# Will this change to a Trainium2 kernel pass its check?

The kernel runs 3 model parts in a row (bertl, mixerl, mpt1b) on the 8 cores of one Trainium2 chip. It is written with Tile and Bass and kept as a source tree under src/, which a build step joins into one file. The check builds it, runs it in the instruction-level simulator with the race detector on, and compares the outputs with a reference. The source before the change passes.

## The change

~~~diff
--- a/src/bertl/attention.py
+++ b/src/bertl/attention.py
@@ -1,55 +1,48 @@
+from itertools import chain
 from src.bertl import inproj, probs, scores
 from src.common.order import run, weave
 from src.common.section import Section
-def _uses(k, s, names, pairs):
-    names = names + [n for n in sorted(k.used, key=str) if isinstance(n, str)]
-    pairs = sorted({*pairs, *(n for n in k.used if not isinstance(n, str))})
-    k.used.clear()
-    for line in (s.pe, s.act, s.dve, s.pool):
-        if line.n:
-            s.ends(line.last(), *(k.a[n] for n in names), *(k.a.pairs[i] for i in pairs))
-def columns_early(k):
+def columns(k):
     nc, a, s = k.nc, k.a, k.s
     out = a.bank(7)[:, :22]
     s.dve.wait(s.pe.mark(nc.tensor.matmul(out, lhsT=a["vecs0"][:], rhs=a["ident"][:22, :22], start=True, stop=True)))
     k.free[7] = s.dve.mark(nc.vector.tensor_copy(out=a["cols0"][:], in_=out))
     s.act.wait(k.free[7])
-QK = ["q0", "q1", "kk", "k0", "k1"]
-def head0(k):
-    with Section(k, "head0") as s:
-        for j in range(3):
-            inproj.flip_tile(k, j)
-        columns_early(k)
-        run(inproj.queries_keys(k, 0, 0))
-        for j in range(3, 5):
-            inproj.flip_tile(k, j)
-        run(inproj.queries_keys(k, 0, 320))
-        _uses(k, s, [f"x{j}" for j in range(5)] + ["xT0", "ident", "wq", "wk", "cols0", "vecs0", "q0", "kk"], range(4))
-def head1(k):
-    with Section(k, "head1") as s:
-        scores.split(k, 0)
-        other = scores.both(k, 0, ((0, 4), (4, 1)))
-        for j in range(5, 8):
-            inproj.flip_tile(k, j, dve=False)
-            run(other, 2)
-        weave(inproj.queries_keys(k, 1, 0), other, 2)
-        for j in range(8, 10):
-            inproj.flip_tile(k, j, dve=False)
-            run(other, 2)
-        weave(inproj.queries_keys(k, 1, 320), other, 2)
-        scores.split(k, 1)
-        run(other)
-        other = scores.both(k, 1, ((0, 1), (1, 4)))
-        for b in range(2):
-            weave(inproj.values(k, b), other, 2)
-        run(other)
-        names = [f"x{j}" for j in range(5, 10)] + ["xT0", "xT1", "ident", "wq", "wk", "wv", "cols0", "v", "bv", "nm", "part"]
-        _uses(k, s, names + QK, range(4))
-def mix(k, chunk):
-    if k.mixing is None:
-        k.mixing = probs.pipeline(k)
-    with Section(k, f"mix{chunk}") as s:
-        while next(k.mixing) < chunk:
+def project(k):
+    flips = lambda tiles, dve: chain(*(inproj.flip_tile(k, j, dve) for j in tiles))
+    run(flips(range(3), True))
+    columns(k)
+    run(inproj.queries_keys(k, 0, 0, dve=True))
+    run(flips((3, 4), True))
+    run(inproj.queries_keys(k, 0, 320, dve=True))
+    other = scores.both(k, 0, ((0, 4), (4, 1)))
+    weave(flips((5, 6, 7), False), other)
+    weave(inproj.queries_keys(k, 1, 0), other)
+    weave(flips((8, 9), False), other)
+    run(other)
+    scores.rows(k)
+    last = inproj.queries_keys(k, 1, 320)
+    run(last, 3)
+    scores.rows(k)
+    run(last)
+    other = scores.both(k, 1, ((0, 1), (1, 4)))
+    weave(inproj.values(k, 0), other)
+    scores.rows(k)
+    weave(inproj.values(k, 1), other, 2)
+    run(other)
+    scores.rows(k)
+def attention(k):
+    a = k.a
+    with Section(k, "attention") as s:
+        project(k)
+        steps = probs.pipeline(k)
+        while next(steps) < 2:
             pass
-        _uses(k, s, [], [])
+        s.ends(s.dve.last(), a["mixA"])
+        run(steps)
+        names = [f"x{j}" for j in range(10)] + [f"p{i}" for i in range(4)]
+        names += ["xT0", "xT1", "ident", "wq", "wk", "wv", "vecs0", "cols0", "q0", "q1", "k0", "k1", "v", "bv", "nm", "part", "ls", "rec"]
+        for line in (s.pe, s.act, s.dve):
+            s.ends(line.last(), *(a[n] for n in names), *a.pairs)
+        s.ends(s.dve.last(), a["mixB"])
 
--- a/src/bertl/inproj.py
+++ b/src/bertl/inproj.py
@@ -21,21 +21,35 @@
             s.act.wait(full)
             k.free[i] = s.act.mark(nc.scalar.copy(out=dst, in_=src))
         k.xt_ready[j].append(k.free[i])
+        yield
 def turn(k):
     k.turns += 1
     return 4 + k.turns % 2
-def queries_keys(k, b, c0):
+def queries_keys(k, b, c0, dve=False):
     nc, a, s = k.nc, k.a, k.s
-    for w, bias, out in (("wq", "b_q", "q0"), ("wk", "b_k", "kk")):
+    cols = slice(b * 640 + c0, b * 640 + c0 + 320)
+    for w, bias, out in (("wq", "b_q", "q"), ("wk", "b_k", "k")):
         i = turn(k)
         bank = a.bank(i)[:, :320]
         s.pe.wait(k.free[i], *(m for j in range(5 if c0 else 3) for m in k.xt_ready[5 * b + j]))
         for n in range(8):
             mm = nc.tensor.matmul(bank, lhsT=a[w][:, n, :], rhs=a[f"xT{b}"][:, n, c0 : c0 + 320], start=n == 0, stop=n == 7)
-        s.act.wait(s.pe.mark(mm))
-        col = a["cols0"][:, COL[bias] : COL[bias] + 1]
-        k.free[i] = s.act.mark(nc.scalar.activation(out=a[out][:, b * 640 + c0 : b * 640 + c0 + 320], in_=bank, func=ACT.Identity, bias=col))
-        k.qk_ready[b] = k.free[i]
+            if n in (2, 5):
+                yield
+        full = s.pe.mark(mm)
+        for h in range(2):
+            hp = slice(64 * h, 64 * h + 64)
+            col = a["cols0"][hp, COL[bias] : COL[bias] + 1]
+            line = s.dve if h and dve else s.act
+            line.wait(full)
+            if h and dve:
+                inst = nc.vector.tensor_scalar(out=a[out + "1"][hp, cols], in0=bank[hp], scalar1=col, scalar2=None, op0=ALU.add)
+            else:
+                inst = nc.scalar.activation(out=a[f"{out}{h}"][hp, cols], in_=bank[hp], func=ACT.Identity, bias=col)
+            k.qk_ready[b, h] = line.mark(inst)
+        if dve:
+            s.pe.wait(k.qk_ready[b, 0])
+        k.free[i] = k.qk_ready[b, 1]
         yield
 def values(k, b):
     nc, a, s = k.nc, k.a, k.s
--- a/src/bertl/plan.py
+++ b/src/bertl/plan.py
@@ -26,9 +26,8 @@
     "wv": (154112, (128, 8, 128), BF, 0, 0),
     "q0": (156160, (128, 1280), BF, 0, 1),
     "q1": (158720, (128, 1280), BF, 0, 1),
-    "kk": (161280, (128, 1280), BF, 0, 1),
-    "k0": (163840, (128, 1280), BF, 0, 1),
-    "k1": (166400, (128, 1280), BF, 0, 1),
+    "k0": (161280, (128, 1280), BF, 0, 1),
+    "k1": (163840, (128, 1280), BF, 0, 1),
     "v": (168960, (128, 10, 256), BF, 0, 1),
     "nm": (174080, (128, 10, 128), BF, 0, 1),
     "mixA": (176640, (128, 8, 96), BF, 0, 1),
--- a/src/bertl/probs.py
+++ b/src/bertl/probs.py
@@ -15,7 +15,6 @@
     s.act.wait(s.pe.mark(mm), k.p_free[slot])
     e = s.act.mark(nc.scalar.activation(out=a[f"p{slot}"][:, :, :w], in_=a.pairs[i][:, :, :w], func=ACT.Exp, scale=0.125))
     k.free[2 * i] = k.free[2 * i + 1] = e
-    k.used |= {f"p{slot}", i, "q0", "q1", "k0", "k1"}
     return e, slot
 def add(k, c, r, e, slot):
     nc, a, s = k.nc, k.a, k.s
@@ -26,17 +25,21 @@
         lhsT = a["v"][:, 5 * b + r, 128 * h : 128 * h + 128]
         mm = nc.tensor.matmul(a.bank(bank + h)[:, :w], lhsT=lhsT, rhs=a[f"p{slot}"][:, h, :w], start=r == 0, stop=r == 4)
     k.p_free[slot] = k.summed = s.pe.mark(mm)
-    k.used |= {f"p{slot}", bank // 2, "v"}
 def divide(k, c):
     nc, a, s = k.nc, k.a, k.s
     _, _, n, group, m0, _ = CHUNKS[c]
     w, bank = n * 128, 4 + 2 * (c % 2)
-    b0, b1, ls, rec = a.bank(bank)[:, :w], a.bank(bank + 1)[:, :w], a["ls"][:64, :w], a["rec"][:, :w]
+    b0, b1, ls, rec = a.bank(bank)[:, :w], a.bank(bank + 1)[:, :w], a["ls"][:, :w], a["rec"][:, :w]
     s.act.wait(k.summed, k.rec_free)
-    s.act.wait(s.act.mark(nc.scalar.activation(out=ls, in_=b0[64:128], func=ACT.Ln)))
-    e = s.act.mark(nc.scalar.activation(out=rec[0:64], in_=ls, func=ACT.Exp, scale=-1.0))
+    m = s.act.mark(nc.scalar.activation(out=ls[0:64], in_=b0[64:128], func=ACT.Ln))
     s.dve.wait(k.summed, k.rec_free)
-    m = s.dve.mark(nc.vector.reciprocal(out=rec[64:128], in_=b1[0:64]))
+    if c < 2:
+        s.act.wait(m)
+        e = s.act.mark(nc.scalar.activation(out=rec[0:64], in_=ls[0:64], func=ACT.Exp, scale=-1.0))
+        m = s.dve.mark(nc.vector.reciprocal(out=rec[64:128], in_=b1[0:64]))
+    else:
+        s.act.wait(s.act.mark(nc.scalar.activation(out=ls[64:128], in_=b1[0:64], func=ACT.Ln)))
+        m = e = s.act.mark(nc.scalar.activation(out=rec, in_=ls, func=ACT.Exp, scale=-1.0))
     view = "p (j s q) -> p j s q"
     out = a["mix" + group][:].rearrange("p s (j q) -> p j s q", q=16)[:, m0 : m0 + n]
     for h, src, wait in ((1, b1, m), (0, b0, e)):
@@ -44,7 +47,6 @@
         s.dve.wait(wait)
         i0, i1 = (x[hp].rearrange(view, s=8, q=16) for x in (src, rec))
         k.free[bank + h] = k.rec_free = s.dve.mark(nc.vector.tensor_tensor(out=out[hp], in0=i0, in1=i1, op=ALU.mult))
-    k.used |= {bank // 2, "ls", "rec", "mix" + group}
 def pipeline(k):
     steps = [(c, r) for c in range(len(CHUNKS)) for r in range(5)]
     made, due, done = [], {}, -1
--- a/src/bertl/scores.py
+++ b/src/bertl/scores.py
@@ -1,22 +1,17 @@
+from src.bertl.inproj import turn
 from src.common.ctx import ALU, AX
-def split(k, b):
-    a, g, s = k.a, k.nc.gpsimd, k.s
-    c = slice(b * 640, (b + 1) * 640)
-    s.pool.wait(k.qk_ready[b])
-    for out, src in ((a["k0"][0:64, c], a["kk"][0:64, c]), (a["k1"][64:128, c], a["kk"][64:128, c]), (a["q1"][:, c], a["q0"][:, c])):
-        k.split_ready[b] = s.pool.mark(g.tensor_copy(out=out, in_=src))
-        s.pool.wait(k.split_ready[b])
 def maxima(k, b, i0, n):
-    nc, a = k.nc, k.a
+    nc, a, s = k.nc, k.a, k.s
     tiles = slice(5 * b + i0, 5 * b + i0 + n)
     keys = b * 640
     for i in range(n + 1):
         for h in range(2):
-            s, hp, bank = k.s, slice(64 * h, 64 * h + 64), a.bank(6 + h)
-            s.pe.wait(k.free[6 + h], k.qk_ready[b])
+            bank = a.bank(6 + h)
+            s.pe.wait(k.free[6 + h], k.qk_ready[b, h])
             for t in range(n) if i == n else (i,):
-                lhsT = a["q0"][hp, (5 * b + i0 + t) * 128 : (5 * b + i0 + t + 1) * 128]
-                out, rhs = (bank, a["kk"][hp, keys : keys + 512]) if i < n else (bank[:, t * 128 : (t + 1) * 128], a["kk"][hp, keys + 512 : keys + 640])
+                lhsT = a[f"q{h}"][:, (5 * b + i0 + t) * 128 : (5 * b + i0 + t + 1) * 128]
+                kh = a[f"k{h}"]
+                out, rhs = (bank, kh[:, keys : keys + 512]) if i < n else (bank[:, t * 128 : (t + 1) * 128], kh[:, keys + 512 : keys + 640])
                 mm = nc.tensor.matmul(out, lhsT=lhsT, rhs=rhs, start=True, stop=True)
             s.dve.wait(s.pe.mark(mm))
             if i < n:
@@ -25,19 +20,21 @@
                 out, src = a["part"][:, tiles, 1 - h, 1], bank[:, : n * 128].rearrange("p (t r) -> p t r", t=n)
             k.free[6 + h] = s.dve.mark(nc.vector.tensor_reduce(out=out, in_=src, axis=AX.X, op=ALU.max))
             yield
-    s = k.s
     s.dve.wait(k.free[6], k.free[7])
     dst = a["nm"][:, tiles, :].rearrange("p t (h z) -> p t h z", h=2)[:, :, :, 0]
     neg = s.dve.mark(nc.vector.tensor_reduce(out=dst, in_=a["part"][:, tiles], axis=AX.X, op=ALU.max, negate=True))
-    s.pe.wait(neg)
+    k.rows_due.append((b, i0, n, neg))
+def rows(k):
+    nc, a, s = k.nc, k.a, k.s
+    b, i0, n, neg = k.rows_due.pop(0)
+    i = turn(k)
+    s.pe.wait(k.free[i], neg)
     for t in range(n):
-        mm = nc.tensor.matmul(a.bank(6)[:, t * 128 : (t + 1) * 128], lhsT=a["nm"][:, 5 * b + i0 + t, :], rhs=a["ident"][:], start=True, stop=True)
-    s.act.wait(s.pe.mark(mm), k.split_ready[b])
+        mm = nc.tensor.matmul(a.bank(i)[:, t * 128 : (t + 1) * 128], lhsT=a["nm"][:, 5 * b + i0 + t, :], rhs=a["ident"][:], start=True, stop=True)
+    s.act.wait(s.pe.mark(mm))
     cols = slice((5 * b + i0) * 128, (5 * b + i0 + n) * 128)
-    nc.scalar.copy(out=a["q0"][64:65, cols], in_=a.bank(6)[64:65, : n * 128])
-    k.free[6] = s.act.mark(nc.scalar.copy(out=a["q1"][0:1, cols], in_=a.bank(6)[0:1, : n * 128]))
-    k.row_ready[b] = k.free[6]
-    yield
+    nc.scalar.copy(out=a["q0"][64:65, cols], in_=a.bank(i)[64:65, : n * 128])
+    k.free[i] = k.row_ready[b] = s.act.mark(nc.scalar.copy(out=a["q1"][0:1, cols], in_=a.bank(i)[0:1, : n * 128]))
 def both(k, b, parts):
     for i0, n in parts:
         yield from maxima(k, b, i0, n)
--- a/src/common/consts.py
+++ b/src/common/consts.py
@@ -8,8 +8,11 @@
         i = s.pool.mark(nc.gpsimd.affine_select(
             out=a["ident"][:], in_=a["ident"][:], compare_op=ALU.not_equal, fill=1.0, base=0, pattern=[[-1, 128]], channel_multiplier=1,
         ))
-        k0, k1 = a["k0"], a["k1"]
-        for ap, value in ((a["nm"][:], 0.0), (a["v"][:], 1.0), (k0[64:128], 0.0), (k1[0:64], 0.0), (k0[64:65], 1.0), (k1[0:1], 1.0)):
+        q0, q1, k0, k1 = (a[n] for n in ("q0", "q1", "k0", "k1"))
+        for ap, value in (
+            (q0[64:128], 0.0), (q1[0:64], 0.0), (k0[64:128], 0.0), (k1[0:64], 0.0), (k0[64:65], 1.0), (k1[0:1], 1.0),
+            (a["nm"][:], 0.0), (a["v"][:], 1.0),
+        ):
             zeros = s.pool.mark(nc.gpsimd.memset(ap, value))
             s.pool.wait(zeros)
         nc.vector.memset(a["ones"][:], 1.0)
@@ -23,7 +26,7 @@
             for j in range(tiles):
                 m = s.dve.mark(nc.vector.tensor_copy(out=a[name][:, j, 16 * j : 16 * j + 16], in_=a["s16"][:]))
         s.ends(m, *(a[n] for n in ("ident", "ones", "s16", "selA", "selB")))
-        s.ends(zeros, *(a[n] for n in ("nm", "v", "k0", "k1")))
+        s.ends(zeros, q0, q1, k0, k1, a["nm"], a["v"])
 def columns(k, vecs, cols, bank):
     nc, a = k.nc, k.a
     at = a[vecs].shape[0]
--- a/src/common/ctx.py
+++ b/src/common/ctx.py
@@ -12,7 +12,6 @@
         self.free = [None] * 8
         self.turns = self.pair_turn = self.p_turn = self.unit = 0
         self.p_free = [None] * 4
-        self.used = set()
-        self.xt_ready, self.qk_ready, self.v_ready, self.split_ready, self.row_ready = {}, {}, {}, {}, {}
-        self.mixing = self.summed = self.rec_free = None
+        self.xt_ready, self.qk_ready, self.v_ready, self.row_ready, self.rows_due = {}, {}, {}, {}, []
+        self.summed = self.rec_free = None
 
--- a/src/schedule.py
+++ b/src/schedule.py
@@ -1,4 +1,5 @@
-from src.bertl import attention, rows
+from src.bertl import rows
+from src.bertl.attention import attention
 from src.bertl import config as bertl
 from src.bertl import loads as bertl_loads
 from src.bertl import plan as bertl_plan
@@ -51,13 +52,10 @@
 def first_link(k):
     a = k.a
     with Link(k, "attention", 4, [a[n][:] for n in ("recvA", "recvB", "allxA0", "allxA1")]) as link:
-        attention.head0(k)
-        attention.head1(k)
         rows.residual(k)
         rows.biases(k)
-        attention.mix(k, 2)
+        attention(k)
         link.scatter(a["recvA"][:], a["mixA"][:], "R p S t -> S p R t")
-        attention.mix(k, 3)
         k.nc.scalar.preload_act_table_set("gelu_apprx_tanh_and_others")
         link.scatter(a["recvB"][:], a["mixB"][:], "R p S t -> S p R t")
         rows.out_proj(k, "A")
~~~

## Review

The diff merges the sections head0, head1 and mix into one section called attention and removes the tile kk. What do the Section class of src/common/section.py, ends and mark do with waits, counts and tile releases?

~~~text
$ cat -n src/common/section.py | sed -n '1,45p'
1	class Line:
2	    def __init__(self, section, eng, sem):
3	        self.section, self.eng, self.sem, self.n, self.seen = section, eng, sem, 0, {}
4	    def mark(self, inst):
5	        inst.then_inc(self.sem, 1)
6	        self.n += 1
7	        return self, self.n
8	    def wait(self, *marks):
9	        for m in marks:
10	            if m is not None and m[0].section is self.section and self.seen.get(m[0], 0) < m[1]:
11	                self.eng.wait_ge(m[0].sem, m[1])
12	                self.seen[m[0]] = m[1]
13	    def last(self):
14	        return (self, self.n) if self.n else None
15	class Sems:
16	    def __init__(self, tc):
17	        names = ("pe", "act", "dve", "pool")
18	        self.sets = [{n: tc.alloc_semaphore(f"{n}_{i}") for n in names} for i in range(3)]
19	        self.turn = 0
20	    def take(self):
21	        self.turn += 1
22	        return self.sets[self.turn % len(self.sets)]
23	class Section:
24	    def __init__(self, k, name):
25	        self.k, self.name = k, name
26	    def __enter__(self):
27	        nc, sems = self.k.nc, self.k.sems.take()
28	        self.pe = Line(self, nc.tensor, sems["pe"])
29	        self.act = Line(self, nc.scalar, sems["act"])
30	        self.dve = Line(self, nc.vector, sems["dve"])
31	        self.pool = Line(self, nc.gpsimd, sems["pool"])
32	        self.done = {}
33	        self.k.s = self
34	        self.guard = self.k.tc.tile_critical(name=self.name, done=self.done)
35	        self.guard.__enter__()
36	        return self
37	    def ends(self, mark, *tensors):
38	        if mark[0].section is self:
39	            self.done.setdefault((mark[0].sem, mark[1]), []).extend(t[:] for t in tensors)
40	    def __exit__(self, *exc):
41	        if exc[0] is None:
42	            for line in (self.pe, self.act, self.dve, self.pool):
43	                if line.n:
44	                    self.done.setdefault((line.sem, line.n), [])
45	        return self.guard.__exit__(*exc)
~~~

Line.mark makes its instruction add one to the semaphore of its line, and Section.ends lists tensors under a semaphore count. Hazards so far: tensors absent from ends, counts of reused semaphore sets, and banks shared by the merged parts. Section.__enter__ opens tile_critical with a done dictionary. Do the pages in docs/ describe what tile_critical orders for the tensors in done, at the start and at the end?

~~~text
$ grep -rnE 'tile_critical|done=' docs
(library or docs, not printed)
~~~

With the old attention.py, which tensors and lines did head0, head1 and mix give to ends, and how do the old parts follow each other?

~~~text
$ cat -n src/bertl/attention.py | sed -n '1,54p'
1	from src.bertl import inproj, probs, scores
2	from src.common.order import run, weave
3	from src.common.section import Section
4	def _uses(k, s, names, pairs):
5	    names = names + [n for n in sorted(k.used, key=str) if isinstance(n, str)]
6	    pairs = sorted({*pairs, *(n for n in k.used if not isinstance(n, str))})
7	    k.used.clear()
8	    for line in (s.pe, s.act, s.dve, s.pool):
9	        if line.n:
10	            s.ends(line.last(), *(k.a[n] for n in names), *(k.a.pairs[i] for i in pairs))
11	def columns_early(k):
12	    nc, a, s = k.nc, k.a, k.s
13	    out = a.bank(7)[:, :22]
14	    s.dve.wait(s.pe.mark(nc.tensor.matmul(out, lhsT=a["vecs0"][:], rhs=a["ident"][:22, :22], start=True, stop=True)))
15	    k.free[7] = s.dve.mark(nc.vector.tensor_copy(out=a["cols0"][:], in_=out))
16	    s.act.wait(k.free[7])
17	QK = ["q0", "q1", "kk", "k0", "k1"]
18	def head0(k):
19	    with Section(k, "head0") as s:
20	        for j in range(3):
21	            inproj.flip_tile(k, j)
22	        columns_early(k)
23	        run(inproj.queries_keys(k, 0, 0))
24	        for j in range(3, 5):
25	            inproj.flip_tile(k, j)
26	        run(inproj.queries_keys(k, 0, 320))
27	        _uses(k, s, [f"x{j}" for j in range(5)] + ["xT0", "ident", "wq", "wk", "cols0", "vecs0", "q0", "kk"], range(4))
28	def head1(k):
29	    with Section(k, "head1") as s:
30	        scores.split(k, 0)
31	        other = scores.both(k, 0, ((0, 4), (4, 1)))
32	        for j in range(5, 8):
33	            inproj.flip_tile(k, j, dve=False)
34	            run(other, 2)
35	        weave(inproj.queries_keys(k, 1, 0), other, 2)
36	        for j in range(8, 10):
37	            inproj.flip_tile(k, j, dve=False)
38	            run(other, 2)
39	        weave(inproj.queries_keys(k, 1, 320), other, 2)
40	        scores.split(k, 1)
41	        run(other)
42	        other = scores.both(k, 1, ((0, 1), (1, 4)))
43	        for b in range(2):
44	            weave(inproj.values(k, b), other, 2)
45	        run(other)
46	        names = [f"x{j}" for j in range(5, 10)] + ["xT0", "xT1", "ident", "wq", "wk", "wv", "cols0", "v", "bv", "nm", "part"]
47	        _uses(k, s, names + QK, range(4))
48	def mix(k, chunk):
49	    if k.mixing is None:
50	        k.mixing = probs.pipeline(k)
51	    with Section(k, f"mix{chunk}") as s:
52	        while next(k.mixing) < chunk:
53	            pass
54	        _uses(k, s, [], [])
~~~

Which bytes and which phases do the rows of src/bertl/plan.py hold, above all q0, q1, kk, k0, k1, ls, rec, p0 to p3 and the mixes?

~~~text
$ cat -n src/bertl/plan.py | sed -n '1,61p'
1	from src.common.ctx import BF, F32
2	PLAN = {
3	    "part": (4384, (128, 10, 2, 2), F32, 0, 1),
4	    "bv": (4544, (128, 128), BF, 0, 0),
5	    "wo": (34816, (128, 8, 1024), BF, 0, 1),
6	    "hi": (34816, (96, 1024), BF, 2, 3),
7	    "lo": (36864, (96, 1024), BF, 2, 3),
8	    "hidB": (38912, (128, 4, 4, 128), BF, 3, 4),
9	    "wu": (51200, (128, 8, 512), BF, 0, 3),
10	    "wd": (59392, (128, 4, 1024), BF, 0, 4),
11	    "recvA": (86016, (128, 8, 96), BF, 0, 1),
12	    "recvB": (87552, (128, 8, 64), BF, 0, 1),
13	    "y0B": (86016, (64, 1024), BF, 4, 4),
14	    "allxA0": (88576, (128, 8, 8, 48), BF, 0, 2),
15	    "allxA1": (94720, (128, 8, 8, 48), BF, 0, 2),
16	    "allxB": (100864, (128, 8, 8, 64), BF, 1, 3),
17	    "xT0": (129536, (128, 8, 640), BF, 0, 0),
18	    "xT1": (139776, (128, 8, 640), BF, 0, 0),
19	    "s": (133632, (128, 1024), F32, 1, 2),
20	    "t": (137728, (128, 1024), F32, 1, 4),
21	    "s2": (141824, (128, 1024), F32, 1, 4),
22	    "x1TA": (145920, (128, 2, 8, 48), BF, 1, 1),
23	    "t2": (145920, (128, 1024), F32, 2, 4),
24	    "wq": (150016, (128, 8, 128), BF, 0, 0),
25	    "wk": (152064, (128, 8, 128), BF, 0, 0),
26	    "wv": (154112, (128, 8, 128), BF, 0, 0),
27	    "q0": (156160, (128, 1280), BF, 0, 1),
28	    "q1": (158720, (128, 1280), BF, 0, 1),
29	    "kk": (161280, (128, 1280), BF, 0, 1),
30	    "k0": (163840, (128, 1280), BF, 0, 1),
31	    "k1": (166400, (128, 1280), BF, 0, 1),
32	    "v": (168960, (128, 10, 256), BF, 0, 1),
33	    "nm": (174080, (128, 10, 128), BF, 0, 1),
34	    "mixA": (176640, (128, 8, 96), BF, 0, 1),
35	    "mixB": (178176, (128, 8, 64), BF, 0, 1),
36	    "xbA": (183808, (96, 1024), F32, 0, 1),
37	    "xbB": (187904, (64, 1024), F32, 0, 1),
38	    "xoA": (192000, (96, 1024), BF, 0, 0),
39	    "xoB": (194048, (64, 1024), BF, 0, 0),
40	    "nrmB": (192000, (64, 1024), BF, 1, 2),
41	    "nrmA": (196096, (96, 1024), BF, 1, 1),
42	    "r_bab": (198144, (96, 1024), F32, 0, 2),
43	    "x1TB": (202240, (128, 8, 64), BF, 2, 2),
44	    "hidA0": (203264, (128, 4, 3, 128), BF, 2, 2),
45	    "hidA1": (206336, (128, 4, 3, 128), BF, 2, 2),
46	    "y0A": (209408, (96, 1024), BF, 2, 4),
47	}
48	for _i, _n in enumerate(("bo", "ga", "ba", "gm", "bm", "bd")):
49	    PLAN["r_" + _n] = (67584 + 2048 * _i, (96, 1024), BF, 0, 4 if _n in ("gm", "bm") else 2)
50	for _i in range(4):
51	    PLAN[f"p{_i}"] = (109056 + 2048 * _i, (128, 2, 512), BF, 1, 1)
52	PLAN["ls"] = (117248, (128, 512), F32, 1, 1)
53	PLAN["rec"] = (119296, (128, 512), F32, 1, 1)
54	for _j in range(10):
55	    PLAN[f"x{_j}"] = (109056 + 2048 * _j, (128, 1024), BF, 0, 0)
56	for _j in range(6):
57	    PLAN[f"part{_j}"] = (109056 + 2048 * _j, (128, 1024), BF, 2, 3)
58	    PLAN[f"rp{_j}"] = (121344 + 2048 * _j, (128, 1024), BF, 1, 3)
59	for _j in range(4):
60	    PLAN[f"part{6 + _j}"] = (43008 + 2048 * _j, (128, 1024), BF, 3, 4)
61	    PLAN[f"rp{6 + _j}"] = (100864 + 2048 * _j, (128, 1024), BF, 4, 4)
~~~

The diff turns flip_tile in src/bertl/inproj.py into a generator and gives queries_keys, already a generator, a dve argument. Which waits and banks does flip_tile use, and what does values do with the same banks?

~~~text
$ cat -n src/bertl/inproj.py | sed -n '1,58p'
1	from src.bertl.config import COL
2	from src.common.ctx import ACT, ALU
3	def flip_tile(k, j, dve=True):
4	    nc, a, s = k.nc, k.a, k.s
5	    x, out = a[f"x{j}"], a[f"xT{j // 5}"]
6	    c = slice(j % 5 * 128, (j % 5 + 1) * 128)
7	    k.xt_ready[j] = []
8	    for half in range(2):
9	        i = 2 * (j % 2) + half
10	        bank = a.bank(i)
11	        s.pe.wait(k.free[i])
12	        for n in range(4):
13	            f = 4 * half + n
14	            mm = nc.tensor.matmul(bank[:, n * 128 : (n + 1) * 128], lhsT=x[:, f::8], rhs=a["ident"][:], start=True, stop=True)
15	        full = s.pe.mark(mm)
16	        src, dst = bank.rearrange("p (n t) -> p n t", n=4), out[:, 4 * half : 4 * half + 4, c]
17	        if half and dve:
18	            s.dve.wait(full)
19	            k.free[i] = s.dve.mark(nc.vector.tensor_copy(out=dst, in_=src))
20	        else:
21	            s.act.wait(full)
22	            k.free[i] = s.act.mark(nc.scalar.copy(out=dst, in_=src))
23	        k.xt_ready[j].append(k.free[i])
24	def turn(k):
25	    k.turns += 1
26	    return 4 + k.turns % 2
27	def queries_keys(k, b, c0):
28	    nc, a, s = k.nc, k.a, k.s
29	    for w, bias, out in (("wq", "b_q", "q0"), ("wk", "b_k", "kk")):
30	        i = turn(k)
31	        bank = a.bank(i)[:, :320]
32	        s.pe.wait(k.free[i], *(m for j in range(5 if c0 else 3) for m in k.xt_ready[5 * b + j]))
33	        for n in range(8):
34	            mm = nc.tensor.matmul(bank, lhsT=a[w][:, n, :], rhs=a[f"xT{b}"][:, n, c0 : c0 + 320], start=n == 0, stop=n == 7)
35	        s.act.wait(s.pe.mark(mm))
36	        col = a["cols0"][:, COL[bias] : COL[bias] + 1]
37	        k.free[i] = s.act.mark(nc.scalar.activation(out=a[out][:, b * 640 + c0 : b * 640 + c0 + 320], in_=bank, func=ACT.Identity, bias=col))
38	        k.qk_ready[b] = k.free[i]
39	        yield
40	def values(k, b):
41	    nc, a, s = k.nc, k.a, k.s
42	    for t0, n in ((0, 4), (4, 1)):
43	        i = turn(k)
44	        bank = a.bank(i)
45	        s.pe.wait(k.free[i], *(m for j in range(5) for m in k.xt_ready[5 * b + j]))
46	        for t in range(n):
47	            for f in range(8):
48	                lhsT = a[f"xT{b}"][:, f, (t0 + t) * 128 : (t0 + t + 1) * 128]
49	                mm = nc.tensor.matmul(bank[:, t * 128 : (t + 1) * 128], lhsT=lhsT, rhs=a["wv"][:, f, :], start=f == 0, stop=f == 7)
50	            if t < n - 1:
51	                yield
52	        s.dve.wait(s.pe.mark(mm))
53	        src = bank[:, : n * 128].rearrange("p (t h e) -> p t h e", t=n, h=2)
54	        bias = a["bv"][:].rearrange("p (h e) -> p h e", h=2).unsqueeze(1).broadcast_to([128, n, 2, 64])
55	        dst = a["v"][:, 5 * b + t0 : 5 * b + t0 + n, :].rearrange("p t (x e) -> p t x e", x=4)[:, :, 0:4:3, :]
56	        k.free[i] = s.dve.mark(nc.vector.tensor_tensor(out=dst, in0=src, in1=bias, op=ALU.add))
57	        k.v_ready[b] = k.free[i]
58	        yield
~~~

The diff changes divide in src/bertl/probs.py so that chunks from 2 on use ls on 128 rows. Which banks, waits and slots do score, add, divide and pipeline use, and when does pipeline yield?

~~~text
$ cat -n src/bertl/probs.py | sed -n '1,62p'
1	from src.common.ctx import ACT, ALU
2	LAG = 2
3	CHUNKS = ((0, 0, 3, "A", 0, 2), (0, 3, 2, "A", 3, 1), (1, 0, 1, "A", 5, 0), (1, 1, 4, "B", 0, 0))
4	def score(k, c, r):
5	    nc, a, s = k.nc, k.a, k.s
6	    b, t0, n = CHUNKS[c][:3]
7	    w = n * 128
8	    cols = slice((5 * b + t0) * 128, (5 * b + t0 + n) * 128)
9	    keys = slice((5 * b + r) * 128, (5 * b + r + 1) * 128)
10	    i = k.pair_turn = (k.pair_turn + 1) % 2
11	    slot = k.p_turn = (k.p_turn + 1) % 4
12	    s.pe.wait(k.free[2 * i], k.row_ready[b])
13	    for h in range(2):
14	        mm = nc.tensor.matmul(a.pairs[i][:, h, :w], lhsT=a[f"k{h}"][:, keys], rhs=a[f"q{h}"][:, cols], start=True, stop=True)
15	    s.act.wait(s.pe.mark(mm), k.p_free[slot])
16	    e = s.act.mark(nc.scalar.activation(out=a[f"p{slot}"][:, :, :w], in_=a.pairs[i][:, :, :w], func=ACT.Exp, scale=0.125))
17	    k.free[2 * i] = k.free[2 * i + 1] = e
18	    k.used |= {f"p{slot}", i, "q0", "q1", "k0", "k1"}
19	    return e, slot
20	def add(k, c, r, e, slot):
21	    nc, a, s = k.nc, k.a, k.s
22	    b, _, n = CHUNKS[c][:3]
23	    w, bank = n * 128, 4 + 2 * (c % 2)
24	    s.pe.wait(e, k.free[bank], k.free[bank + 1], k.v_ready[b])
25	    for h in range(2):
26	        lhsT = a["v"][:, 5 * b + r, 128 * h : 128 * h + 128]
27	        mm = nc.tensor.matmul(a.bank(bank + h)[:, :w], lhsT=lhsT, rhs=a[f"p{slot}"][:, h, :w], start=r == 0, stop=r == 4)
28	    k.p_free[slot] = k.summed = s.pe.mark(mm)
29	    k.used |= {f"p{slot}", bank // 2, "v"}
30	def divide(k, c):
31	    nc, a, s = k.nc, k.a, k.s
32	    _, _, n, group, m0, _ = CHUNKS[c]
33	    w, bank = n * 128, 4 + 2 * (c % 2)
34	    b0, b1, ls, rec = a.bank(bank)[:, :w], a.bank(bank + 1)[:, :w], a["ls"][:64, :w], a["rec"][:, :w]
35	    s.act.wait(k.summed, k.rec_free)
36	    s.act.wait(s.act.mark(nc.scalar.activation(out=ls, in_=b0[64:128], func=ACT.Ln)))
37	    e = s.act.mark(nc.scalar.activation(out=rec[0:64], in_=ls, func=ACT.Exp, scale=-1.0))
38	    s.dve.wait(k.summed, k.rec_free)
39	    m = s.dve.mark(nc.vector.reciprocal(out=rec[64:128], in_=b1[0:64]))
40	    view = "p (j s q) -> p j s q"
41	    out = a["mix" + group][:].rearrange("p s (j q) -> p j s q", q=16)[:, m0 : m0 + n]
42	    for h, src, wait in ((1, b1, m), (0, b0, e)):
43	        hp = slice(64 * h, 64 * h + 64)
44	        s.dve.wait(wait)
45	        i0, i1 = (x[hp].rearrange(view, s=8, q=16) for x in (src, rec))
46	        k.free[bank + h] = k.rec_free = s.dve.mark(nc.vector.tensor_tensor(out=out[hp], in0=i0, in1=i1, op=ALU.mult))
47	    k.used |= {bank // 2, "ls", "rec", "mix" + group}
48	def pipeline(k):
49	    steps = [(c, r) for c in range(len(CHUNKS)) for r in range(5)]
50	    made, due, done = [], {}, -1
51	    for i in range(len(steps) + LAG):
52	        if i < len(steps):
53	            made.append(score(k, *steps[i]))
54	        if i >= LAG:
55	            c, r = steps[i - LAG]
56	            add(k, c, r, *made[i - LAG])
57	            if r == 4:
58	                due[i + CHUNKS[c][5]] = c
59	        if i in due:
60	            done = due[i]
61	            divide(k, done)
62	        yield done
~~~

Those lines showed: p0 to p3, ls and rec lie on the bytes of x0 to x5; the DVE writes cols0 in columns and now also reads it in queries_keys, where it waits on the PE mark full. The docs search pointed to docs/trainium-docs/programming-models/02-tile.md from line 118. What orders accesses within one engine and at entry there, and how do counts start?

~~~text
$ cat -n docs/trainium-docs/programming-models/02-tile.md | sed -n '116,170p'
(library or docs, not printed)
~~~

The Tile page showed that Tile puts no waits between the instructions of one tile_critical body, also on a single engine; that with done= a listed value is counted from entry, the count of the listed semaphore at that point being added to the body's own wait_ge on it; and that with done= tensors given common bytes by alloc_sbuf_tensor_at under unlike names are ordered as aliases outside bodies and at their edges. The same search pointed to docs/trainium-docs/engines/02-vector-engine.md line 355, on an ordering between two instructions that Tile leaves out inside a critical section. Does that page say whether a DVE instruction sees the write of the DVE instruction before it, for example in a scalar operand?

~~~text
$ cat -n docs/trainium-docs/engines/02-vector-engine.md | sed -n '325,375p'
(library or docs, not printed)
~~~

The vector page, line 325, warns that on trn2, in the default relaxed ordering, a DVE instruction can read stale data of the DVE instruction right before it when no semaphore stands between them. Open still is the DVE write and read of cols0 on one engine. Do the pages in docs/ say whether the detector reports an unwaited same-engine pair, or takes a held instruction as ordered?

~~~text
$ grep -rnE 'unwaited|[Hh]eld instruction|is held|not held|reads? stale|read-after-write|race detector (reports|treats|takes|orders|counts|does)' docs
(library or docs, not printed)
~~~

The docs search pointed to docs/trainium-docs/engines/04-gpsimd-engine.md line 145, where the race detector reports an unwaited pair. Which pair is that, and does the text reach other engines than the Pool?

~~~text
$ cat -n docs/trainium-docs/engines/04-gpsimd-engine.md | sed -n '134,148p'
(library or docs, not printed)
~~~

The Pool page, lines 137 to 145, showed that the simulator's race detector reports a Pool instruction that reads, with no wait, partitions which another Q7 core wrote in the Pool instruction before it; lines 333 to 354 of the vector page define held, and what they have the detector report is the hang. For the cols0 pair a passing example would weigh, and src/ may hold orderings of the DVE with itself. Which lines of src/ make the DVE wait, and does one of them make it wait for the mark of the cols0 copy, free[7], outside maxima?

~~~text
$ grep -rnE 'dve\.wait\(|cols0|free\[7\]' src
src/bertl/inproj.py:18:            s.dve.wait(full)
src/bertl/inproj.py:36:        col = a["cols0"][:, COL[bias] : COL[bias] + 1]
src/bertl/inproj.py:52:        s.dve.wait(s.pe.mark(mm))
src/bertl/probs.py:38:    s.dve.wait(k.summed, k.rec_free)
src/bertl/probs.py:44:        s.dve.wait(wait)
src/bertl/rows.py:30:            s.dve.wait(full)
src/bertl/rows.py:45:        marks = flip_rows(k, a["nrm" + g][:], rows, pair, out, a["cols0"], COL["g_a"], COL["b_a"])
src/bertl/rows.py:47:            s.ends(m, x1T, a.pairs[pair], a["cols0"])
src/bertl/rows.py:60:            s.dve.wait(hi)
src/bertl/rows.py:94:                s.dve.wait(s.dve.mark(nc.vector.tensor_tensor(out=x, in0=src, in1=x, op=ALU.add)))
src/bertl/attention.py:14:    s.dve.wait(s.pe.mark(nc.tensor.matmul(out, lhsT=a["vecs0"][:], rhs=a["ident"][:22, :22], start=True, stop=True)))
src/bertl/attention.py:15:    k.free[7] = s.dve.mark(nc.vector.tensor_copy(out=a["cols0"][:], in_=out))
src/bertl/attention.py:16:    s.act.wait(k.free[7])
src/bertl/attention.py:27:        _uses(k, s, [f"x{j}" for j in range(5)] + ["xT0", "ident", "wq", "wk", "cols0", "vecs0", "q0", "kk"], range(4))
src/bertl/attention.py:46:        names = [f"x{j}" for j in range(5, 10)] + ["xT0", "xT1", "ident", "wq", "wk", "wv", "cols0", "v", "bv", "nm", "part"]
src/bertl/scores.py:21:            s.dve.wait(s.pe.mark(mm))
src/bertl/scores.py:29:    s.dve.wait(k.free[6], k.free[7])
src/schedule.py:41:    cols, col = ("cols0", bertl.COL["b_up"]) if layer == "bertl" else ("cols1", mixerl.COL["b_c0up"])
src/common/consts.py:18:        s.dve.wait(i)
src/common/consts.py:21:        s.dve.wait(r, z2)
src/common/consts.py:33:        s.dve.wait(m)
src/common/plan.py:10:    "cols0": (3328, (128, 22), F32, 0, 3),
src/common/norms.py:5:    s.dve.wait(*after)
src/common/norms.py:10:    s.dve.wait(*after)
src/common/norms.py:11:    s.dve.wait(s.dve.mark(v.bn_aggr(out=ln[:rows, 12:14], in_=ln[:rows, 0:12].rearrange("p (c s) -> p c s", s=6))))
src/common/norms.py:12:    s.dve.wait(s.dve.mark(v.tensor_scalar(out=half, in0=var, scalar1=0.5, scalar2=eps / 2, op0=ALU.mult, op1=ALU.add)))
src/common/norms.py:15:        s.dve.wait(m)
src/common/norms.py:16:        s.dve.wait(s.dve.mark(v.tensor_scalar(out=t, in0=y, scalar1=y, scalar2=half, op0=ALU.mult, op1=ALU.mult)))
src/mixerl/tokens.py:35:            s.dve.wait(full)
src/mixerl/channels.py:42:            s.dve.wait(full)
~~~

The printed dve.wait lines show norms.py lines 11, 12 and 16 making the DVE wait on marks of its own instructions; outside maxima, no dve.wait there names the cols0 copy mark. DVE marks 1 to 3 are the copies of flips 0 to 2, the cols0 copy is mark 4, and the first wq matmul waits on marks up to 3. Does the check report this pair?

## Verdict

1. The change merges head0, head1 and mix into one section, removes kk and the Pool copies, and lets the DVE write the second head's q and k for batch 0.
2. Before, cols0 was written by the DVE, and ACT read it in queries_keys after act.wait(free[7]) (attention.py lines 15 and 16).
3. Now the DVE also reads cols0, as scalar1, after dve.wait(full). At the first wq that mark does not cover the cols0 copy: xt_ready of x0 to x2 reaches DVE mark 3, the copy is mark 4, and ACT's wait comes after its flip marks. The wk matmul is covered, through qk_ready[0, 0]. By the 02-tile.md page Tile adds no wait between the instructions of a section's body, also on one engine, and the vector page warns of stale same-engine reads.
4. Aliases: p0 to p3, ls and rec lie on x0 to x5. ACT and DVE write them after PE marks that follow the flips, so this is closed.
5. Banks: scores.rows takes its own turn and waits on free[i] and neg; pairs 0 and 1 are covered by row_ready.
6. mixA is listed at the DVE count after chunk 2 (mark of divide).
7. Still open: the page's held model likely holds the DVE read on the chip, since its quadrant changes, but the lines give that rule for hangs. The unwaited pair weighs most and likely is reported.

Forecast: data race.

## The check

~~~text
tile_stack_bertl_mixerl_mpt1b.py: 32 modules, 1146 lines
E   concourse.bass_interp.WorkerRaceCondition: Worker process crashed during simulation: 1 (exit code 1), 2 (exit code 1), 3 (exit code 1), 4 (exit code 1), 5 (exit code 1), 6 (exit code 1), 8 (exit code 1)
E   Worker 1 raised bass_rust.RaceCondition: Serialization hazard (Pool instruction with Q7 core 4 writing SBUF partitions 64-79 then Pool instruction with Q7 core 0 writing SBUF partitions 64-79): the earlier instruction is Pool instruction #7 and engine Pool is only synchronized with Pool instructions through #5 when the current instruction issues; two Q7 cores both reading, or both writing, the same 16 SBUF partitions at the same time can corrupt data and hang the Pool engine (seen on trn2 hardware). Make the Pool engine wait for the earlier instruction's completion before it issues the current one.
E   Earlier instruction:
E   I-181 :  PL TensorScalarAffineSelect out=[dt.bfloat16@timed_kernel/ident_178_set:[[128, 128], [1, 128]]] in=[R[Pool_val_1065353216_182], dt.bfloat16@timed_kernel/ident_178_set:[[128, 128], [1, 128]]] base=0 pattern=[[-1, 128]] channel_multiplier=1 compare_op=AluOpType.not_equal fill_value=nan  update:S[pool_1]++1 layer=timed_kernel
E   Current instruction:
E   I-190 :  PL Memset out=[dt.bfloat16@timed_kernel/q0_184_set+81920:[[1280, 64], [1, 1280]]] mode=Const constant=0  update:S[pool_1]++1 layer=timed_kernel
E   (The other workers' errors are in this exception's `raised`, and on stderr.)
1 failed
~~~

## Finding the cause

The run did not show the cols0 pair; it named a Pool pair in matrices, the affine_select of ident and the memset of q0 from partition 64, written by different Q7 cores with no wait between. Which waits stand between these two instructions in src/common/consts.py as it is now?

~~~text
$ cat -n src/common/consts.py | sed -n '3,30p'
3	def matrices(k):
4	    nc, a = k.nc, k.a
5	    with Section(k, "matrices") as s:
6	        z = s.pool.mark(nc.gpsimd.memset(a["ident"][:], 0.0))
7	        s.pool.wait(z)
8	        i = s.pool.mark(nc.gpsimd.affine_select(
9	            out=a["ident"][:], in_=a["ident"][:], compare_op=ALU.not_equal, fill=1.0, base=0, pattern=[[-1, 128]], channel_multiplier=1,
10	        ))
11	        q0, q1, k0, k1 = (a[n] for n in ("q0", "q1", "k0", "k1"))
12	        for ap, value in (
13	            (q0[64:128], 0.0), (q1[0:64], 0.0), (k0[64:128], 0.0), (k1[0:64], 0.0), (k0[64:65], 1.0), (k1[0:1], 1.0),
14	            (a["nm"][:], 0.0), (a["v"][:], 1.0),
15	        ):
16	            zeros = s.pool.mark(nc.gpsimd.memset(ap, value))
17	            s.pool.wait(zeros)
18	        nc.vector.memset(a["ones"][:], 1.0)
19	        nc.vector.memset(a["selA"][:], 0.0)
20	        z2 = s.dve.mark(nc.vector.memset(a["selB"][:], 0.0))
21	        s.dve.wait(i)
22	        with nc.allow_low_precision("sums of one 1.0"):
23	            r = s.dve.mark(nc.vector.tensor_reduce(out=a["s16"][:], in_=a["ident"][:].rearrange("p (r q) -> p q r", q=16), axis=AX.X, op=ALU.add))
24	        s.dve.wait(r, z2)
25	        for name, tiles in (("selA", 6), ("selB", 4)):
26	            for j in range(tiles):
27	                m = s.dve.mark(nc.vector.tensor_copy(out=a[name][:, j, 16 * j : 16 * j + 16], in_=a["s16"][:]))
28	        s.ends(m, *(a[n] for n in ("ident", "ones", "s16", "selA", "selB")))
29	        s.ends(zeros, q0, q1, k0, k1, a["nm"], a["v"])
30	def columns(k, vecs, cols, bank):
~~~

The message named the instructions I-181 and I-190 of the Pool. Which other race, hazard or conflict messages does check.log hold for the remaining workers, and does one of them concern cols0?

~~~text
$ grep -rnE 'Worker [0-9]+ raised|RaceCondition|hazard|cols0|src/' check.log
29:bass_rust.RaceCondition: Serialization hazard (Pool instruction with Q7 core 4 writing SBUF partitions 64-79 then Pool instruction with Q7 core 0 writing SBUF partitions 64-79): the earlier instruction is Pool instruction #7 and engine Pool is only synchronized with Pool instructions through #5 when the current inst
47:bass_rust.RaceCondition: Serialization hazard (Pool instruction with Q7 core 4 writing SBUF partitions 64-79 then Pool instruction with Q7 core 0 writing SBUF partitions 64-79): the earlier instruction is Pool instruction #7 and engine Pool is only synchronized with Pool instructions through #5 when the current inst
65:bass_rust.RaceCondition: Serialization hazard (Pool instruction with Q7 core 4 writing SBUF partitions 64-79 then Pool instruction with Q7 core 0 writing SBUF partitions 64-79): the earlier instruction is Pool instruction #7 and engine Pool is only synchronized with Pool instructions through #5 when the current inst
83:bass_rust.RaceCondition: Serialization hazard (Pool instruction with Q7 core 4 writing SBUF partitions 64-79 then Pool instruction with Q7 core 0 writing SBUF partitions 64-79): the earlier instruction is Pool instruction #7 and engine Pool is only synchronized with Pool instructions through #5 when the current inst
101:bass_rust.RaceCondition: Serialization hazard (Pool instruction with Q7 core 4 writing SBUF partitions 64-79 then Pool instruction with Q7 core 0 writing SBUF partitions 64-79): the earlier instruction is Pool instruction #7 and engine Pool is only synchronized with Pool instructions through #5 when the current ins
119:bass_rust.RaceCondition: Serialization hazard (Pool instruction with Q7 core 4 writing SBUF partitions 64-79 then Pool instruction with Q7 core 0 writing SBUF partitions 64-79): the earlier instruction is Pool instruction #7 and engine Pool is only synchronized with Pool instructions through #5 when the current ins
137:bass_rust.RaceCondition: Serialization hazard (Pool instruction with Q7 core 4 writing SBUF partitions 64-79 then Pool instruction with Q7 core 0 writing SBUF partitions 64-79): the earlier instruction is Pool instruction #7 and engine Pool is only synchronized with Pool instructions through #5 when the current ins
155:E   concourse.bass_interp.WorkerRaceCondition: Worker process crashed during simulation: 1 (exit code 1), 2 (exit code 1), 3 (exit code 1), 4 (exit code 1), 5 (exit code 1), 6 (exit code 1), 8 (exit code 1)
156:E   Worker 1 raised bass_rust.RaceCondition: Serialization hazard (Pool instruction with Q7 core 4 writing SBUF partitions 64-79 then Pool instruction with Q7 core 0 writing SBUF partitions 64-79): the earlier instruction is Pool instruction #7 and engine Pool is only synchronized with Pool instructions through #5
~~~

The printed consts.py shows a Pool wait on z before the affine_select and one after each memset of the loop, but none between the affine_select, line 8, and the first memset, line 16. The log lines shown name the same Pool pair for the workers and none names cols0. Does one Pool wait on i clear this report, and what does the check say of the rest?

The message names the Pool affine_select of ident (consts.py line 8) and the memset that follows it, now q0[64:128]. The affine_select spans partitions 0 to 127, so Q7 core 4 writes partitions 64 to 79; the memset starts at partition 64, so Q7 core 0 writes those same partitions. Line 7 waits for the ident memset and line 17 waits after each memset, but the affine_select mark i is waited on by the DVE alone in this section, at line 21. The old list began with nm over all 128 partitions, where the cores likely keep their own partitions; its first half-height memset came after a wait. The change set it off by adding a memset of q0[64:128] at the head of the list, line 13.

~~~diff
--- a/src/common/consts.py
+++ b/src/common/consts.py
@@ -8,6 +8,7 @@
         i = s.pool.mark(nc.gpsimd.affine_select(
             out=a["ident"][:], in_=a["ident"][:], compare_op=ALU.not_equal, fill=1.0, base=0, pattern=[[-1, 128]], channel_multiplier=1,
         ))
+        s.pool.wait(i)
         q0, q1, k0, k1 = (a[n] for n in ("q0", "q1", "k0", "k1"))
         for ap, value in (
             (q0[64:128], 0.0), (q1[0:64], 0.0), (k0[64:128], 0.0), (k1[0:64], 0.0), (k0[64:65], 1.0), (k1[0:1], 1.0),
~~~

The Pool report between the affine_select and the memset of q0 should go away, since the Pool now waits on mark i. The unwaited DVE read of cols0 after its DVE write likely either passes as held by its quadrant change or comes up as the next race report; a pass is slightly more likely.

~~~text
tile_stack_bertl_mixerl_mpt1b.py: 32 modules, 1147 lines
E   concourse.bass_interp.WorkerRaceCondition: Worker process crashed during simulation: 1 (exit code 1), 2 (exit code 1), 3 (exit code 1), 4 (exit code 1), 5 (exit code 1), 6 (exit code 1), 7 (exit code 1), 8 (exit code 1)
E   Worker 1 raised bass_rust.RaceCondition: Single-core race (core 0)
E   READ(timed_kernel/cols0_464) without proper synchronization with prior op WRITE(timed_kernel/cols0_464) which is DVE instruction #18, but this READ is only synchronized with DVE instructions through #17.
E   Prior Instruction I-465 : DVE TensorCopy wait:S[pe_2]>=1 out=[dt.float32@timed_kernel/cols0_464_set:[[22, 128], [1, 22]]] in=[dt.float32@pair3_set+512:[[1024, 128], [1, 22]]]  update:S[dve_2]++1 layer=timed_kernel
E   Current Instruction I-482 : DVE TensorScalarPtr wait:S[pool_1]>=10 out=[dt.bfloat16@timed_kernel/q1_186_set+81920:[[1280, 64], [1, 320]]] in=[dt.float32@pair2_set+66048:[[1024, 64], [1, 320]], dt.float32@timed_kernel/cols0_464_set+1408:[[22, 64], [1, 1]]] op0=AluOpType.add reverse0=False op1=AluOpType.bypass reverse1=False apply_transpose=False is_tensor_scalar_addr=False is_scalar_tensor_tensor=False is_tensor_tensor_scan=False negate_second_output=False  update:S[dve_2]++1 layer=timed_kernel
E   Prior WRITE AP: PhysicalAccessPattern(ap=[[22, 128], [1, 22]], offset=0, dtype=dt.float32, dynamic_ap_info=None, memref='timed_kernel/cols0_464', memsetref='timed_kernel/cols0_464_set', shape_register=None, bass_ap=None)
E   Current READ AP: PhysicalAccessPattern(ap=[[22, 64], [1, 1]], offset=1408, dtype=dt.float32, dynamic_ap_info=None, memref='timed_kernel/cols0_464', memsetref='timed_kernel/cols0_464_set', shape_register=None, bass_ap=None)
E   Shadow view of prior WRITE:108
E   Shadow view of current READ:135
E   Prior Instruction Traceback:
E     File "test_sim_stack_bertl_mixerl_mpt1b.py", line 1161, in test_tile_stack_bertl_mixerl_mpt1b
E       _rtest()
E     File "test_sim_stack_bertl_mixerl_mpt1b.py", line 867, in test_tile_stack_bertl_mixerl_mpt1b
E       _ret = tile_stack_bertl_mixerl_mpt1b_kernel(tc, ins, outs)
E     File "src/main.py:6, in tile_stack_bertl_mixerl_mpt1b_kernel
E       schedule__run(tc, ins, outs)
E     File "src/schedule.py:37, in schedule__run
E       schedule__first_link(k)
E     File "src/schedule.py:57, in schedule__first_link
E       bertl_attention__attention(k)
E     File "src/bertl/attention.py:37, in bertl_attention__attention
E       bertl_attention__project(k)
E     File "src/bertl/attention.py:14, in bertl_attention__project
E       bertl_attention__columns(k)
E     File "src/bertl/attention.py:9, in bertl_attention__columns
E       k.free[7] = s.dve.mark(nc.vector.tensor_copy(out=a["cols0"][:], in_=out))
E   Current Instruction Traceback:
E     File "test_sim_stack_bertl_mixerl_mpt1b.py", line 1161, in test_tile_stack_bertl_mixerl_mpt1b
E       _rtest()
E     File "test_sim_stack_bertl_mixerl_mpt1b.py", line 867, in test_tile_stack_bertl_mixerl_mpt1b
E       _ret = tile_stack_bertl_mixerl_mpt1b_kernel(tc, ins, outs)
E     File "src/main.py:6, in tile_stack_bertl_mixerl_mpt1b_kernel
E       schedule__run(tc, ins, outs)
E     File "src/schedule.py:37, in schedule__run
E       schedule__first_link(k)
E     File "src/schedule.py:57, in schedule__first_link
E       bertl_attention__attention(k)
E     File "src/bertl/attention.py:37, in bertl_attention__attention
E       bertl_attention__project(k)
E     File "src/bertl/attention.py:15, in bertl_attention__project
...
E     File "src/bertl/inproj.py:46, in bertl_inproj__queries_keys
E       inst = nc.vector.tensor_scalar(out=a[out + "1"][hp, cols], in0=bank[hp], scalar1=col, scalar2=None, op0=common_ctx__ALU.add)
E   caused by RuntimeError: in instruction I-482: OpDebugInfo(OpDebugInfoData { op_name: None, tensorizer_id: None, filename: Some("tile_stack_bertl_mixerl_mpt1b.py"), lineno: Some(130), bass_funcname: Some("bertl_inproj__queries_keys"), kernel_name: Some("test_tile_stack_bertl_mixerl_mpt1b:timed_kernel"), 
E   (The other workers' errors are in this exception's `raised`, and on stderr.)
1 failed
~~~

The Pool report did not come back, and the check named the cols0 pair: the DVE copy at attention.py line 9 and the DVE tensor_scalar at inproj.py line 46, synchronized through DVE instruction 17 where 18 is the write. A quadrant change did not count as order. Does one DVE wait on the copy's mark clear this report, and does the kernel then pass?

The message names a read of cols0 by the DVE tensor_scalar at inproj.py line 46, after the DVE tensor_copy at attention.py line 9 that writes it, with the DVE synchronized through its instruction 17 while the write is instruction 18. In columns the ACT waits on free[7], the mark of that copy, but the DVE does not. The tensor_scalar for the second head waits on the PE mark full; its matmul group waited on the xt_ready marks of x0 to x2, which come before the copy. In the old code queries_keys read cols0 on the ACT. The change set the race off by giving the second head of batch 0 to the DVE with dve=True, and adding no DVE wait on free[7].

~~~diff
--- a/src/bertl/attention.py
+++ b/src/bertl/attention.py
@@ -8,6 +8,7 @@
     s.dve.wait(s.pe.mark(nc.tensor.matmul(out, lhsT=a["vecs0"][:], rhs=a["ident"][:22, :22], start=True, stop=True)))
     k.free[7] = s.dve.mark(nc.vector.tensor_copy(out=a["cols0"][:], in_=out))
     s.act.wait(k.free[7])
+    s.dve.wait(k.free[7])
 def project(k):
     flips = lambda tiles, dve: chain(*(inproj.flip_tile(k, j, dve) for j in tiles))
     run(flips(range(3), True))
~~~

The cols0 report should go away, because the DVE waits on the mark of its own copy before it reads the bias column. The kernel likely passes; the remaining bank, alias and row orders that were read all have waits, though values have not been seen in a run.

~~~text
tile_stack_bertl_mixerl_mpt1b.py: 32 modules, 1148 lines
Relative error of output 0 in the simulator: 3.112e-03
Relative error of output 1 in the simulator: 4.528e-03
Relative error of output 2 in the simulator: 5.285e-03
1 passed
~~~

The fix was run again with one part left out at a time (lines of the changed kernel):
- src/bertl/attention.py:11: needed; without it: E   concourse.bass_interp.WorkerRaceCondition: Worker process crashed during simulation: 1 (exit code 1), 2 (exit code 1), 3 (exit code 1), 4 (exit code 1), 5 (exit code 1), 6 (exit code 1), 7 (exit c
- src/common/consts.py:11: needed; without it: E   concourse.bass_interp.WorkerRaceCondition: Worker process crashed during simulation: 1 (exit code 1), 2 (exit code 1), 3 (exit code 1), 4 (exit code 1), 5 (exit code 1), 6 (exit code 1), 7 (exit c

## Why

In src/common/consts.py the change put a memset of q0[64:128] right after the affine_select of ident, with no Pool wait between; the verdict run reported Q7 cores 4 and 0 writing partitions 64-79. In queries_keys the DVE began to read cols0, written by the DVE in columns; at the first wq its wait on full did not cover that copy, and the first try's run reported the read. The second try passed, and leaving out either added wait gave a WorkerRaceCondition again.

The first try left the cols0 pair unwaited, a pass as held being rated likelier; the quadrant change did not count as order.

In these runs each of the two new pairs failed without a wait on the earlier instruction's mark and held with it; the source before the change, which passed, had neither pair.

Read before the verdict: src/common/section.py:1-45, src/bertl/attention.py:1-54, src/bertl/plan.py:1-61, src/bertl/inproj.py:1-58, src/bertl/probs.py:1-62, docs/trainium-docs/programming-models/02-tile.md:116-170, docs/trainium-docs/engines/02-vector-engine.md:325-375, docs/trainium-docs/engines/04-gpsimd-engine.md:134-148.
